# Will this change to a Trainium2 kernel pass its check?

The kernel runs 3 model parts in a row (nomic, lumina, bloom560) on the 8 cores of one Trainium2 chip. It is written with Tile and Bass and kept as a source tree under src/, which a build step joins into one file. The check builds it, runs it in the instruction-level simulator with the race detector on, and compares the outputs with a reference. The source before the change passes.

## The change

~~~diff
--- a/src/common/norms.py
+++ b/src/common/norms.py
@@ -1,9 +1,9 @@
 from src.common.rsqrt import rsqrt
 from src.common.types import ALU
-def moments(env, mv, stats, x, chunk):
-    nc, n = env.nc, x.shape[1] // chunk
-    for i in range(n):
-        nc.vector.bn_stats(stats[:, 6 * i : 6 * i + 6], x[:, i * chunk : (i + 1) * chunk])
+def moments(env, mv, stats, pieces):
+    nc, n = env.nc, len(pieces)
+    for i, x in enumerate(pieces):
+        nc.vector.bn_stats(stats[:, 6 * i : 6 * i + 6], x)
     nc.vector.bn_aggr(mv, stats[:, 0 : 6 * n].rearrange("p (n s) -> p n s", s=6))
 def inverse_std(env, rstd, var, tmp, eps):
     rsqrt(env, rstd, var, 1.0, eps, tmp)
--- a/src/lumina/mix.py
+++ b/src/lumina/mix.py
@@ -2,7 +2,7 @@
 from src.common.small import columns
 from src.common.types import ALU, BF, F32, P
 from src.lumina import plan
-from src.lumina.config import D, EPS, HEADS, KC, NT
+from src.lumina.config import EPS, HEADS, KC, NT
 def send(env):
     mix, s = env.sb("l.mix"), env.sb("l.send")
     env.nc.gpsimd.memset(s[64:P, :, 1, :], 0.0)
@@ -13,26 +13,33 @@
             pe.transpose(env, t[:, i, :], mix[:, i, lo:hi])
         pe.copy(env, "act" if a else "dve", s[0:n, :, a, :], t[:])
     env.exchange.scatter((env.sb("l.recv")[:], s[:], "R p S a c -> S p a R c"), quiet=True)
+def scale_weights(env):
+    mod2 = env.stream.take("l.mod2")
+    for i in range(6):
+        w = env.stream.take(f"l.wo{i}")
+        for q in range(2):
+            env.nc.vector.tensor_tensor(out=w[:, q, :], in0=w[:, q, :], in1=mod2[:], op=ALU.mult)
 def project(env, beside):
-    nc, r, third, wide = env.nc, env.sb("l.recv"), env.sb("l.third"), env.stream.take("l.wide")
+    nc, r, third, wide, x = env.nc, env.sb("l.recv"), env.sb("l.third"), env.stream.take("l.wide"), env.sb("n.ym")
     for h in range(2):
         nc.scalar.dma_start(out=third[64 * h : 64 * (h + 1)], in_=r[0:64, 1, h::2, :])
     y = env.ps(plan.PROJ, [P, 3, 512], F32, "l.proj")
+    for at, src in ((0, x[:, 0:512]), (512, x[:, 512:768]), (768, x[:, 0:256]), (1024, x[:, 256:768])):
+        n = src.shape[1]
+        nc.tensor.matmul(y[:, at // 512, at % 512 : at % 512 + n], lhsT=env.consts.ident[:], rhs=src, start=at != 768, stop=False, skip_group_check=True)
     pieces = [r[:, 0, i, :] for i in range(8)] + [third[:, i, :] for i in range(4)]
     for i, lhsT in enumerate(pieces):
         w = env.stream.take(f"l.wo{i // 2}")
         for j in range(3):
-            nc.tensor.matmul(y[:, j, :], lhsT=lhsT, rhs=w[:, i % 2, j * 512 : (j + 1) * 512], start=i == 0, stop=i == 11)
+            nc.tensor.matmul(y[:, j, :], lhsT=lhsT, rhs=w[:, i % 2, j * 512 : (j + 1) * 512], start=False, stop=i == 11, skip_group_check=True)
         if i % 2:
             env.stream.done(f"l.wo{i // 2}")
-    x1, t, h = env.sb("l.x1"), env.arena.fresh("l.ln"), env.sb("l.h")
-    nc.vector.tensor_tensor(out=t[:], in0=y[:].rearrange("p a b -> p (a b)"), in1=wide[:, 0, :], op=ALU.mult)
-    x = env.sb("n.ym")[:].unsqueeze(1).to_broadcast([P, 2, D // 2])
-    nc.vector.tensor_tensor(out=x1[:].rearrange("p (a b) -> p a b", a=2), in0=t[:].rearrange("p (a b) -> p a b", a=2), in1=x, op=ALU.add)
-    c = columns(env)
-    norms.moments(env, c[:, 24:26], c[:, 0:18], x1[:], 512)
+    x1, t, h, c = env.sb("l.x1"), env.arena.fresh("l.ln"), env.sb("l.h"), columns(env)
+    for j in range(3):
+        pe.copy(env, "act", x1[:, j * 512 : (j + 1) * 512], y[:, j, :])
+    norms.moments(env, c[:, 24:26], c[:, 0:18], [x1[:, j * 512 : (j + 1) * 512] for j in range(3)])
     norms.inverse_std(env, c[:, 26:27], c[:, 25:26], c[:, 27:28], EPS)
-    norms.affine(env, h[:], x1[:], c[:, 24:25], c[:, 26:27], wide[:, 2, :], wide[:, 1, :], t[:])
+    norms.affine(env, h[:], x1[:], c[:, 24:25], c[:, 26:27], wide[:, 1, :], wide[:, 0, :], t[:])
     beside()
     for i in range(2):
         ps = env.ps(plan.ROWT, [P, KC // 2, P], BF, "l.rowt")
--- a/src/lumina/plan.py
+++ b/src/lumina/plan.py
@@ -22,7 +22,8 @@
         Buffer("l.mod0", [P, KC], BF, N_MIX, L_QKV),
         Buffer("l.modrows", [MODS * KC, P], BF, N_FFN, N_FFN),
         Buffer("l.modf", [P, MODS * KC], F32, N_MIX, N_FFN),
-        Buffer("l.wide", [P, 3, D], BF, L_MIX, L_MIX),
+        Buffer("l.mod2", [P, D], BF, L_ATT, L_MIX),
+        Buffer("l.wide", [P, 2, D], BF, L_MIX, L_MIX),
         Buffer("l.mod5", [P, D], BF, L_MIX, L_OUT),
         Buffer("l.wf", [P, KZ, w], BF, N_MIX, L_QKV),
         Buffer("l.brow", [1, w], BF, N_MIX, L_QKV),
@@ -80,16 +81,16 @@
         out.append(Load(f"l.wo{4 + i}", [P, 2, D], BF, parts))
     mods = env.nc.dram_tensor("l_mods", [MODS * KC, P], BF)
     flat = mods[:, :].rearrange("(m c) p -> m (c p)", m=MODS)
-    wide = [(lambda t, m=m: t[:, m - 2, :], flat[m, :].partition_broadcast(P)) for m in range(2, 5)]
-    wide = [Load("l.wide", [P, 3, D], BF, wide, buffer="l.wide", reads=[mods[:, :]])]
-    five = [(lambda t: t[:], flat[5, :].partition_broadcast(P))]
-    wide.append(Load("l.mod5", [P, D], BF, five, buffer="l.mod5", reads=[mods[:, :]]))
+    spread = lambda name, shape, parts: Load(name, shape, BF, parts, buffer=name, reads=[mods[:, :]])
+    row = lambda m: flat[m, :].partition_broadcast(P)
+    two, five = (spread(f"l.mod{m}", [P, D], [(lambda t: t[:], row(m))]) for m in (2, 5))
+    wide = spread("l.wide", [P, 2, D], [(lambda t, m=m: t[:, m - 3, :], row(m)) for m in (3, 4)])
     blocks = [block_loads(env, i) for i in range(BLOCKS)]
     use = blocks[0][0:2] + blocks[1][0:2] + blocks[0][2:]
     for i in range(2, len(blocks)):
         use += blocks[i][0:2] + blocks[i - 1][2:]
     use += blocks[-1][2:]
-    use[4:4] = cache + wide
+    use[4:4] = [two] + cache + [wide, five]
     for i, ld in beside:
         at = use.index(blocks[i][0]) if i < BLOCKS else use.index(blocks[-1][2])
         use[at:at] = [ld]
--- a/src/nomic/ffn.py
+++ b/src/nomic/ffn.py
@@ -2,6 +2,7 @@
 from src.common.types import F32, P
 from src.nomic import plan
 from src.nomic.config import BLOCK, EXTRA, HIDDEN, KC, MAIN
+from src.nomic.rows import residual
 BLOCKS, N = HIDDEN // BLOCK, BLOCK // P
 def up(env, pipe, b):
     hT, hid, w = env.sb("n.hT"), env.sb("n.hid"), env.stream.take(f"n.gu{b}")
@@ -14,10 +15,13 @@
 def down(env):
     hid, last = env.sb("n.hid"), HIDDEN // P - 1
     y = env.ps(plan.DOWN_MAIN, [MAIN, 2, 512], F32, "n.dm")
+    for j in range(2):
+        lhsT, rhs = residual(env, env.sb("n.hm"), j)
+        env.nc.tensor.matmul(y[:, j, 0:384], lhsT=lhsT, rhs=rhs, start=True, stop=False)
     for k in range(last + 1):
         w = env.stream.take(f"n.down{k // 4}")
         for j in range(2):
-            env.nc.tensor.matmul(y[:, j, 0:384], lhsT=hid[:, k, :], rhs=w[:, k % 4, j * 384 : (j + 1) * 384], start=k == 0, stop=k == last)
+            env.nc.tensor.matmul(y[:, j, 0:384], lhsT=hid[:, k, :], rhs=w[:, k % 4, j * 384 : (j + 1) * 384], start=False, stop=k == last)
     return y
 def up_extra(env, q):
     hT, hid = env.sb("n.hxT"), env.sb("n.hidx")
--- a/src/nomic/finish.py
+++ b/src/nomic/finish.py
@@ -6,7 +6,7 @@
 W = D // segments.PARTS
 def hand_over(env, eps, dest):
     y, z, zT, t = env.sb("n.ym"), env.sb("n.z"), env.sb("n.zT"), columns(env)
-    norms.moments(env, t[:, 24:26], t[:, 0:12], y[:], 384)
+    norms.moments(env, t[:, 24:26], t[:, 0:12], [y[:, j * 384 : (j + 1) * 384] for j in range(2)])
     norms.inverse_std(env, t[:, 26:27], t[:, 25:26], t[:, 27:28], eps)
     norms.standardize(env, z[:], y[:], t[:, 24:25], t[:, 26:27])
     ps = env.ps(plan.ZT, [P, KC, P], BF, "n.ztp")
--- a/src/nomic/mix.py
+++ b/src/nomic/mix.py
@@ -22,8 +22,8 @@
     wo, hm = env.stream.take("n.wo"), env.sb("n.hm")
     y = env.ps(plan.PROJ_MAIN, [MAIN, 2, 512], F32, "n.pm")
     for j in range(2):
-        pe.accumulate(env, y[:, j, 0:384], pairs(env.sb("n.recvm"), wo, slice(j * 384, (j + 1) * 384)))
-    rows.main_norm(env, y, env.sb("n.xmain")[:], hm[:], 0)
+        pe.accumulate(env, y[:, j, 0:384], [rows.residual(env, env.sb("n.xmain"), j)] + pairs(env.sb("n.recvm"), wo, slice(j * 384, (j + 1) * 384)))
+    rows.main_norm(env, y, hm[:], 0)
     beside()
     t = env.ps(plan.ROWT, [P, KC, MAIN], BF, "n.rowt")
     for k in range(KC):
--- a/src/nomic/rows.py
+++ b/src/nomic/rows.py
@@ -4,17 +4,19 @@
 from src.nomic import plan
 from src.nomic.config import EPS
 H = segments.HEIGHT
-def main_norm(env, y, x, out, i):
+def residual(env, x, j):
+    return env.consts.ident[:], x[:, j * 384 : (j + 1) * 384]
+def main_norm(env, y, out, i):
     s, t, vec = env.arena.fresh("n.ln"), columns(env), env.sb("n.vec")
     split = lambda v: v.rearrange("p (j c) -> p j c", j=2)
-    env.nc.vector.tensor_tensor(out=split(s[:]), in0=y[:, :, 0:384], in1=split(x), op=ALU.add)
-    norms.moments(env, t[:, 24:26], t[:, 0:12], s[:], 384)
+    norms.moments(env, t[:, 24:26], t[:, 0:12], [y[:, j, 0:384] for j in range(2)])
     norms.inverse_std(env, t[:, 26:27], t[:, 25:26], t[:, 27:28], EPS)
-    norms.affine(env, out, s[:], t[:, 24:25], t[:, 26:27], vec[:, i, :], vec[:, i + 1, :])
+    gain, bias = (split(vec[:, k, :]) for k in (i, i + 1))
+    norms.affine(env, split(out), y[:, :, 0:384], t[:, 24:25], t[:, 26:27], gain, bias, split(s[:]))
 def extra_norm(env, y, x, out, i):
     s, t, vec = env.arena.fresh("n.lnx"), columns(env)[0:H], env.sb("n.vecx")
     env.nc.vector.tensor_tensor(out=s[:], in0=y, in1=x, op=ALU.add)
-    norms.moments(env, t[:, 24:26], t[:, 0:6], s[:], 256)
+    norms.moments(env, t[:, 24:26], t[:, 0:6], [s[:]])
     segments.share_moments(env, env.ps(plan.SHARE, [H, 2], F32, "n.share")[:], t[:, 24:26], t[:, 28:29])
     norms.inverse_std(env, t[:, 26:27], t[:, 25:26], t[:, 27:28], EPS)
     norms.affine(env, out, s[:], t[:, 24:25], t[:, 26:27], vec[:, i, :], vec[:, i + 1, :])
--- a/src/schedule.py
+++ b/src/schedule.py
@@ -73,7 +73,7 @@
     for b in range(nffn.BLOCKS):
         nffn.up(env, pipe, b)
         beside_nomic(env, b)
-    rows.main_norm(env, nffn.down(env), env.sb("n.hm")[:], env.sb("n.ym")[:], 2)
+    rows.main_norm(env, nffn.down(env), env.sb("n.ym")[:], 2)
     nfinish.hand_over(env, lconfig.EPS, env.sb("l.z"))
     for q in range(1, 4):
         nffn.up_extra(env, q)
@@ -94,13 +94,14 @@
 def lumina(env):
     att = attention.Attention(env, "l.", lconfig.NT, lconfig.NR, lconfig.HEADS, lplan.ATT, env.sb("l.mix"), 4)
     lqkv.run(env, att)
-    env.stream.allow("b.k", "b.v")
+    env.stream.allow("l.mod2", "b.k", "b.v")
     cache.start(env)
     nfinish.store(env)
     att.run()
     lmix.send(env)
     env.stream.allow("l.wide", "l.mod5")
     env.stream.pause()
+    lmix.scale_weights(env)
     cache.tables(env)
     pe.warm(env, lplan.WARM, 26, "l.warm")
     lmix.project(env, lambda: [cache.flip_keys(env, b) for b in range(16)])
~~~

## Review

The diff replaces the multiplication by wide[:, 0, :] after the projection with weights scaled in place by the new tile l.mod2, and takes streamed tiles in scale_weights before project takes them again. Where are take, allow, pause, done and the stream itself defined and called in src/?

~~~text
$ grep -rnE 'stream|def (take|allow|pause|done)|class ' src
src/bloom560/tokens.py:15:    env.exchange.gather((env.sb("b.msgs")[:], msg[:], p), (env.sb("b.x1s")[:], env.sb("b.x1own")[:], p), stream="bloom", quiet=True)
src/bloom560/tokens.py:30:    env.exchange.gather((env.sb("b.parts")[:], part[:].rearrange("p k b -> p (k b)"), "R p c -> S p R c"), stream="bloom", quiet=True)
src/bloom560/plan.py:4:from src.common.stream import Load
src/bloom560/ffn.py:11:    w = [env.stream.take(f"b.wo{i}") for i in range(2)]
src/bloom560/ffn.py:16:        env.stream.done(f"b.wo{i}")
src/bloom560/ffn.py:22:    w = env.stream.take("b.up")
src/bloom560/ffn.py:26:    env.stream.done("b.up")
src/bloom560/ffn.py:37:    w = env.stream.take("b.down")
src/bloom560/ffn.py:41:    env.stream.done("b.down")
src/bloom560/ffn.py:43:    env.exchange.gather((env.sb("b.parts")[:], part[:].rearrange("p k b -> p (k b)"), "R p c -> S p R c"), stream="bloom", quiet=True)
src/bloom560/cache.py:35:    return env.stream.take("b.k")[:, b].rearrange("p h c e -> p (h c e)").rearrange("p (c k) -> p c k", c=C)
src/bloom560/cache.py:40:            pe.transpose(env, t[h * 64 : (h + 1) * 64, c, :], env.stream.take("b.k")[:, b, h, c, :])
src/bloom560/cache.py:43:    flat = (env.stream.take(n)[:].rearrange("p b h c e -> p (b h c e)") for n in ("b.k", "b.v"))
src/bloom560/attend.py:28:    nc, v, pT, d, mix = env.nc, env.stream.take("b.v"), env.sb("b.pT"), env.sb("b.d"), env.sb("b.mix")
src/bloom560/attend.py:40:    env.exchange.gather((env.sb("b.mixall")[:], mix[:], "R p b -> S p R b"), stream="bloom", quiet=True)
src/bloom560/qkv.py:6:    nc, h, qkv, w = env.nc, env.sb("b.h"), env.sb("b.qkv"), env.stream.take("b.wqkv")
src/bloom560/qkv.py:10:    env.stream.done("b.wqkv")
src/schedule.py:13:from src.common.stream import Stream
src/schedule.py:54:        env.stream = Stream(env, loads, "ring")
src/schedule.py:55:        env.stream.pump()
src/schedule.py:97:    env.stream.allow("b.k", "b.v")
src/schedule.py:102:    env.stream.allow("l.wide", "l.mod5")
src/schedule.py:103:    env.stream.pause()
src/schedule.py:110:    steps = [None] * 7 + chain.steps(env, lambda n: env.stream.take(f"l.{n}0"))
src/schedule.py:121:                env.stream.done(n)
src/common/arena.py:5:class Buffer:
src/common/arena.py:38:class Arena:
src/common/stream.py:3:class Load:
src/common/stream.py:30:class Stream:
src/common/stream.py:36:        self.sems = [env.tc.alloc_semaphore(f"stream{i}") for i in range(LANES)]
src/common/stream.py:48:        section(self.env, self.env.nc.sync, sem, "stream_" + ld.name, t, [(dst(t), src) for dst, src in ld.parts], hold, ld.reads)
src/common/stream.py:49:    def allow(self, *names):
src/common/stream.py:55:    def pause(self):
src/common/stream.py:61:    def take(self, name):
src/common/stream.py:64:    def done(self, name):
src/common/order.py:1:class Spread:
src/common/consts.py:6:class Consts:
src/common/env.py:1:class Env:
src/common/env.py:4:        self.arena = self.stream = self.exchange = self.consts = self.pid = self.mods = None
src/common/attention.py:20:class Attention:
(79 lines in all)
~~~

The grep puts class Stream at src/common/stream.py:30, with take at 61 and done at 64, and the changed allow call at src/schedule.py:97. How does the stream release loads, on which lanes and semaphores, and does take wait for the load?

~~~text
$ cat -n src/common/stream.py | sed -n '1,75p'
1	from src.common.types import size_of
2	LANES = 10
3	class Load:
4	    def __init__(self, name, shape, dtype, parts, buffer=None, pad=0, reads=()):
5	        self.name, self.shape, self.dtype, self.parts, self.buffer, self.reads = name, list(shape), dtype, parts, buffer, reads
6	        self.size = -(-size_of(shape, dtype) // 64) * 64 + pad
7	def place_in_ring(loads, size):
8	    at, laps, spans = 0, [], []
9	    for ld in loads:
10	        if ld.buffer:
11	            spans.append((0, 0))
12	            laps.append((0, []))
13	            continue
14	        if at + ld.size > size:
15	            at = 0
16	        over = [i for i, (a, b) in enumerate(spans) if a < at + ld.size and at < b]
17	        spans.append((at, at + ld.size))
18	        laps.append((at, over))
19	        at += ld.size
20	    return laps
21	def section(env, queue, sem, name, tile, moves, hold=None, reads=()):
22	    listed = [tile, *reads] + ([] if hold is None else [hold])
23	    with env.tc.tile_critical(name=name.replace(".", "_"), done={(sem, 16 * len(moves)): listed}):
24	        if hold is not None:
25	            queue.keepalive_nop([queue.lower_ap(hold)])
26	        for dst, src in moves:
27	            queue.dma_start(out=dst, in_=src).then_inc(sem, 16)
28	def at_once(env, queue, name, tile, moves):
29	    section(env, queue, env.tc.alloc_semaphore(name.replace(".", "_")), name, tile, moves)
30	class Stream:
31	    def __init__(self, env, loads, ring):
32	        self.env, self.loads, self.ring = env, loads, ring
33	        self.place = place_in_ring(loads, env.arena.plan[ring].total)
34	        self.index = {ld.name: i for i, ld in enumerate(loads)}
35	        self.tiles, self.finished, self.holds, self.allowed, self.issued, self.paused = {}, set(), {}, set(), 0, False
36	        self.sems = [env.tc.alloc_semaphore(f"stream{i}") for i in range(LANES)]
37	    def pump(self):
38	        while self.issued < len(self.loads):
39	            ld, (at, over) = self.loads[self.issued], self.place[self.issued]
40	            if self.paused or (ld.buffer and ld.name not in self.allowed) or any(i not in self.finished for i in over):
41	                return
42	            t = self.env.sb(ld.buffer) if ld.buffer else self.env.arena.bytes_at(self.ring, at, ld.shape, ld.dtype)
43	            self._issue(ld, t, self.sems[self.issued % LANES])
44	            self.tiles[ld.name] = t
45	            self.issued += 1
46	    def _issue(self, ld, t, sem):
47	        hold = self.holds.get(ld.name)
48	        section(self.env, self.env.nc.sync, sem, "stream_" + ld.name, t, [(dst(t), src) for dst, src in ld.parts], hold, ld.reads)
49	    def allow(self, *names):
50	        self.allowed |= set(names)
51	        self.pump()
52	    def hold_next(self, tile):
53	        if self.issued < len(self.loads):
54	            self.holds[self.loads[self.issued].name] = tile
55	    def pause(self):
56	        self.paused = True
57	    def resume(self, tile):
58	        self.paused = False
59	        self.hold_next(tile)
60	        self.pump()
61	    def take(self, name):
62	        assert name in self.tiles, f"{name} is not under way: the ring is at {self.loads[self.issued].name}"
63	        return self.tiles[name]
64	    def done(self, name):
65	        self.finished.add(self.index[name])
66	        self.tiles.pop(name)
67	        self.pump()
~~~

take is a lookup in a table, each load gets lane issued % 10, one blocked load stops all loads behind it, and done lets later loads reuse the ring. Where do l.mod2, l.wide and the l.wo loads stand in the list, and what are the stage bounds in src/lumina/plan.py, which the diff edits?

~~~text
$ cat -n src/lumina/plan.py | sed -n '1,80p'
1	import concourse.bass as bass
2	from src.common import attention
3	from src.common.arena import Buffer
4	from src.common.stages import L_ATT, L_FFN, L_MIX, L_OUT, L_QKV, N_FFN, N_LOAD, N_MIX, N_OUT
5	from src.common.stream import Load
6	from src.common.types import BF, F32, P
7	from src.lumina.config import BLOCK, BLOCKS, D, HEADS, HIDDEN, KC, KZ, MODS, NR, NT
8	COND, MOD, BIAS, WIDE, WARM = (7, 1, 1), (0, 1, 1), (4, 2, 1), (6, 1, 1), (5, 1, 1)
9	QKV, TR0 = (0, 2, 2), (6, 1, 2)
10	ATT = {"s0": ((0, 1, 3), (3, 1, 3)), "s": ((0, 1, 1), (1, 1, 1)), "st": (2, 2, 2), "pv": (6, 2, 1), "tr": (0, 1, 1), "tr0": TR0}
11	MIXT = (6, 1, 2)
12	PROJ, ROWT = (0, 3, 1), (3, 1, 2)
13	GATE, UP, DOWN = (0, 1, 1), (1, 1, 1), (2, 3, 1)
14	def buffers(last):
15	    w = 3 * HEADS * 64
16	    return attention.buffers("l.", NT, NR, HEADS, L_QKV, L_ATT) + [
17	        Buffer("l.cond", [P, 64], BF, N_LOAD, N_MIX),
18	        Buffer("l.rows", [KC, 2, P], BF, N_LOAD, N_MIX),
19	        Buffer("l.mod", [P, 9], F32, N_LOAD, N_MIX),
20	        Buffer("l.modall", [P, 8, 9], F32, N_LOAD, L_FFN),
21	        Buffer("l.identf", [P, P], F32, N_LOAD, L_MIX),
22	        Buffer("l.mod0", [P, KC], BF, N_MIX, L_QKV),
23	        Buffer("l.modrows", [MODS * KC, P], BF, N_FFN, N_FFN),
24	        Buffer("l.modf", [P, MODS * KC], F32, N_MIX, N_FFN),
25	        Buffer("l.wide", [P, 3, D], BF, L_MIX, L_MIX),
26	        Buffer("l.mod5", [P, D], BF, L_MIX, L_OUT),
27	        Buffer("l.wf", [P, KZ, w], BF, N_MIX, L_QKV),
28	        Buffer("l.brow", [1, w], BF, N_MIX, L_QKV),
29	        Buffer("l.fold", [P, w], BF, N_MIX, N_FFN, copies=2),
30	        Buffer("l.angles", [P, 2, NR, 32], BF, N_LOAD, N_FFN),
31	        Buffer("l.gains", [P, 2, 64], BF, N_LOAD, N_FFN),
32	        Buffer("l.cc", [P, NR, 2, 64], BF, N_MIX, L_QKV),
33	        Buffer("l.ss", [P, NR, 2, 64], BF, N_MIX, L_QKV),
34	        Buffer("l.z", [P, 8, KZ, P], BF, N_OUT, L_QKV),
35	        Buffer("l.raw", [P, 2, 2, HEADS, 64], BF, L_QKV, L_QKV, copies=3),
36	        Buffer("l.sq", [P, 2, 2, HEADS, 64], BF, L_QKV, L_QKV, copies=2),
37	        Buffer("l.rope", [P, 4, HEADS, 64], BF, L_QKV, L_QKV, copies=4),
38	        Buffer("l.mix", [P, NT, HEADS * 64], BF, L_ATT, L_MIX),
39	        Buffer("l.send", [P, 8, 2, P], BF, L_ATT, L_MIX),
40	        Buffer("l.recv", [P, 2, 8, P], BF, L_ATT, L_MIX),
41	        Buffer("l.third", [P, 4, P], BF, L_MIX, L_MIX),
42	        Buffer("l.x1", [P, D], F32, L_MIX, L_OUT),
43	        Buffer("l.h", [P, D], BF, L_MIX, L_MIX),
44	        Buffer("l.ln", [P, D], F32, L_MIX, L_MIX),
45	        Buffer("l.lnf", [P, D // 3], F32, L_OUT, L_OUT, copies=2),
46	        Buffer("l.hT", [P, 2, KC, P], BF, L_ATT, L_FFN),
47	        Buffer("l.hTown", [P, 1, KC, P], BF, L_MIX, L_FFN),
48	        Buffer("l.hidT", [P, BLOCK // P, 2, P], BF, L_FFN, L_FFN, copies=2),
49	        Buffer("l.th", [P, 2, 2, P], BF, L_FFN, L_FFN, copies=2),
50	        Buffer("l.tmp", [P, 2, 2, P], F32, L_FFN, L_FFN, copies=2),
51	        Buffer("l.acc", [P, D], F32, L_FFN, L_OUT, copies=2),
52	        Buffer("l.give", [P, D], BF, L_FFN, L_OUT),
53	        Buffer("l.got", [P, D], BF, L_ATT, L_OUT),
54	        Buffer("l.y", [P, D], BF, L_OUT, last),
55	    ]
56	def chunks(w, row, n):
57	    return w[row : row + n * P, :].rearrange("(k p) c -> p k c", p=P)
58	def early_loads(ins):
59	    mod = ins["lumina_w_mod"]
60	    out = [Load(f"l.wmod{i}", [P, 2, 9 * P], BF, [(lambda t: t[:], chunks(mod, 2 * i * P, 2))]) for i in range(KC // 2)]
61	    parts = []
62	    for i, n in enumerate(("k", "q", "v")):
63	        parts.append((lambda t, i=i: t[:, :, i * 192 : (i + 1) * 192], chunks(ins["lumina_w_" + n], 0, KC)))
64	    return out + [Load("l.wqkv", [P, KC, 3 * HEADS * 64], BF, parts)]
65	def block_loads(env, i):
66	    at = (env.pid % 2) * (HIDDEN // 2) + ((env.pid // 2 + i) % BLOCKS) * BLOCK
67	    out = []
68	    for n in ("gate", "up"):
69	        src = env.ins["lumina_w_" + n][:, bass.ds(at, BLOCK)].rearrange("(k p) c -> p k c", p=P)
70	        out.append(Load(f"l.{n}{i}", [P, KC, BLOCK], BF, [(lambda t: t[:], src)]))
71	    src = env.ins["lumina_w_down"][bass.ds(at, BLOCK), :].rearrange("(k p) c -> p k c", p=P)
72	    return out + [Load(f"l.down{i}", [P, 4, D], BF, [(lambda t: t[:], src)])]
73	def loads(env, cache, beside):
74	    wo = env.ins["lumina_w_o"].rearrange("(r q) c -> q r c", q=HEADS * 64)
75	    out = []
76	    for i in range(4):
77	        out.append(Load(f"l.wo{i}", [P, 2, D], BF, [(lambda t: t[:], wo[0:P, 2 * i : 2 * i + 2])]))
78	    for i in range(2):
79	        parts = [(lambda t, h=h: t[64 * h : 64 * (h + 1)], wo[P:, 4 * i + h : 4 * i + 4 : 2]) for h in range(2)]
80	        out.append(Load(f"l.wo{4 + i}", [P, 2, D], BF, parts))
~~~

The list of l.wo and cache loads is assembled further down in src/lumina/plan.py, as the hunk at line 80 shows. Which loads stand before position 4 and behind the cache loads, with how many parts each?

~~~text
$ cat -n src/lumina/plan.py | sed -n '60,115p'
60	    out = [Load(f"l.wmod{i}", [P, 2, 9 * P], BF, [(lambda t: t[:], chunks(mod, 2 * i * P, 2))]) for i in range(KC // 2)]
61	    parts = []
62	    for i, n in enumerate(("k", "q", "v")):
63	        parts.append((lambda t, i=i: t[:, :, i * 192 : (i + 1) * 192], chunks(ins["lumina_w_" + n], 0, KC)))
64	    return out + [Load("l.wqkv", [P, KC, 3 * HEADS * 64], BF, parts)]
65	def block_loads(env, i):
66	    at = (env.pid % 2) * (HIDDEN // 2) + ((env.pid // 2 + i) % BLOCKS) * BLOCK
67	    out = []
68	    for n in ("gate", "up"):
69	        src = env.ins["lumina_w_" + n][:, bass.ds(at, BLOCK)].rearrange("(k p) c -> p k c", p=P)
70	        out.append(Load(f"l.{n}{i}", [P, KC, BLOCK], BF, [(lambda t: t[:], src)]))
71	    src = env.ins["lumina_w_down"][bass.ds(at, BLOCK), :].rearrange("(k p) c -> p k c", p=P)
72	    return out + [Load(f"l.down{i}", [P, 4, D], BF, [(lambda t: t[:], src)])]
73	def loads(env, cache, beside):
74	    wo = env.ins["lumina_w_o"].rearrange("(r q) c -> q r c", q=HEADS * 64)
75	    out = []
76	    for i in range(4):
77	        out.append(Load(f"l.wo{i}", [P, 2, D], BF, [(lambda t: t[:], wo[0:P, 2 * i : 2 * i + 2])]))
78	    for i in range(2):
79	        parts = [(lambda t, h=h: t[64 * h : 64 * (h + 1)], wo[P:, 4 * i + h : 4 * i + 4 : 2]) for h in range(2)]
80	        out.append(Load(f"l.wo{4 + i}", [P, 2, D], BF, parts))
81	    mods = env.nc.dram_tensor("l_mods", [MODS * KC, P], BF)
82	    flat = mods[:, :].rearrange("(m c) p -> m (c p)", m=MODS)
83	    wide = [(lambda t, m=m: t[:, m - 2, :], flat[m, :].partition_broadcast(P)) for m in range(2, 5)]
84	    wide = [Load("l.wide", [P, 3, D], BF, wide, buffer="l.wide", reads=[mods[:, :]])]
85	    five = [(lambda t: t[:], flat[5, :].partition_broadcast(P))]
86	    wide.append(Load("l.mod5", [P, D], BF, five, buffer="l.mod5", reads=[mods[:, :]]))
87	    blocks = [block_loads(env, i) for i in range(BLOCKS)]
88	    use = blocks[0][0:2] + blocks[1][0:2] + blocks[0][2:]
89	    for i in range(2, len(blocks)):
90	        use += blocks[i][0:2] + blocks[i - 1][2:]
91	    use += blocks[-1][2:]
92	    use[4:4] = cache + wide
93	    for i, ld in beside:
94	        at = use.index(blocks[i][0]) if i < BLOCKS else use.index(blocks[-1][2])
95	        use[at:at] = [ld]
96	    return mods, out + use
~~~

The list that loads returns begins with l.wo0 to l.wo5, and use begins with two gate/up pairs; l.mod2 enters at position 4 of use, before cache. l.proj has banks 0 to 2, one copy. Open: lane sharing, bank 1 start flags, operand dtypes, life of n.ym, and n.dm opened before n.hid. What banks and stages do the nomic tiles in the diff have?

~~~text
$ cat -n src/nomic/plan.py | sed -n '1,60p'
1	from src.common import attention, segments
2	from src.common.arena import Buffer
3	from src.common.stages import L_MIX, L_QKV, N_ATT, N_FFN, N_LOAD, N_MIX, N_OUT, N_QKV
4	from src.common.stream import Load
5	from src.common.types import BF, F32, P
6	from src.nomic.config import BLOCK, D, EXTRA, GROUPS, HEADS, HIDDEN, KC, MAIN, NR, NT, ROWS
7	QKV, XT, TR0, WARM = (0, 2, 2), (4, 1, 2), (6, 1, 2), (7, 1, 1)
8	ATT = {"s0": ((0, 1, 2), (2, 2, 2)), "s": ((0, 1, 1), (1, 2, 1)), "st": (3, 2, 2), "pv": (7, 1, 1), "tr": (0, 1, 1), "tr0": TR0}
9	MIXT = (5, 1, 2)
10	PROJ_MAIN, PROJ_EXTRA, ROWT, SHARE = (0, 2, 1), (7, 1, 1), (2, 1, 1), (6, 1, 1)
11	GATE, UP, DOWN_MAIN = (0, 1, 2), (2, 1, 2), (4, 2, 1)
12	ZT = (6, 1, 1)
13	X_EARLY, X_LATE, X_DOWN = ((6, 1, 1), (7, 1, 1)), ((0, 1, 2), (2, 1, 2)), (4, 1, 1)
14	WO_PAD = 1536
15	def buffers():
16	    seg = [segments.HEIGHT, D // segments.PARTS]
17	    return attention.buffers("n.", NT, NR, HEADS, N_QKV, N_ATT) + [
18	        Buffer("n.xin", [P, NR, D], BF, N_LOAD, N_QKV),
19	        Buffer("n.xT", [P, KC, ROWS], BF, N_LOAD, N_QKV),
20	        Buffer("n.xmain", [P, D], BF, N_LOAD, N_MIX),
21	        Buffer("n.xextra", seg, BF, N_LOAD, N_FFN),
22	        Buffer("n.angles", [P, 2, NT, 32], BF, N_LOAD, N_QKV, copies=2),
23	        Buffer("n.cc", [P, NR, 64], BF, N_LOAD, N_QKV),
24	        Buffer("n.ss", [P, NR, 64], BF, N_LOAD, N_QKV),
25	        Buffer("n.rope", [P, HEADS, 64], BF, N_QKV, N_QKV, copies=4),
26	        Buffer("n.wkv", [P, KC, 2 * HEADS * 64], BF, N_LOAD, N_QKV),
27	        Buffer("n.wq", [P, KC, HEADS * 64], BF, N_LOAD, N_QKV),
28	        Buffer("n.mix", [P, NT, HEADS * 64], BF, N_ATT, N_MIX),
29	        Buffer("n.sendm", [P, 8, 2, 64], BF, N_ATT, N_MIX),
30	        Buffer("n.sendx", [P, 8, 2, 16], BF, N_ATT, N_MIX),
31	        Buffer("n.recvm", [P, 2, 8, 64], BF, N_LOAD, N_MIX),
32	        Buffer("n.recvx", [P, 2, 8, 16], BF, N_LOAD, N_FFN),
33	        Buffer("n.vec", [P, 4, D], BF, N_LOAD, N_OUT),
34	        Buffer("n.vecx", [seg[0], 4, seg[1]], BF, N_LOAD, L_QKV),
35	        Buffer("n.hm", [P, D], BF, N_MIX, N_OUT),
36	        Buffer("n.hx", seg, BF, N_FFN, L_QKV),
37	        Buffer("n.ln", [P, D], F32, N_MIX, N_OUT),
38	        Buffer("n.lnx", seg, F32, N_FFN, L_QKV),
39	        Buffer("n.hT", [P, KC, MAIN], BF, N_MIX, N_FFN),
40	        Buffer("n.hxT", [P, KC, EXTRA], BF, N_FFN, L_QKV),
41	        Buffer("n.hid", [P, HIDDEN // P, MAIN], BF, N_FFN, N_FFN),
42	        Buffer("n.hidx", [P, HIDDEN // P, EXTRA], BF, N_FFN, L_QKV),
43	        Buffer("n.th", [P, 3, MAIN], BF, N_FFN, L_QKV, copies=2),
44	        Buffer("n.tmp", [P, 3, MAIN], F32, N_FFN, L_QKV, copies=2),
45	        Buffer("n.ym", [P, D], BF, N_OUT, L_MIX),
46	        Buffer("n.yx", seg, BF, L_QKV, L_QKV),
47	        Buffer("n.z", [P, D], BF, N_OUT, N_OUT),
48	        Buffer("n.zT", [P, KC, P], BF, N_OUT, N_OUT),
49	    ]
50	def chunks(w, row, n):
51	    return w[row : row + n * P, :].rearrange("(k p) c -> p k c", p=P)
52	def loads(ins):
53	    wo = ins["nomic_w_o"].rearrange("(g r) c -> r g c", r=HEADS * 64)
54	    out = [Load("n.wo", [P, 2 * GROUPS, D], BF, [(lambda t: t[:, 0:GROUPS, :], wo[0:P]), (lambda t: t[0:64, GROUPS:, :], wo[P:])], pad=WO_PAD)]
55	    for b in range(HIDDEN // BLOCK):
56	        parts = []
57	        for i, w in enumerate(("nomic_w_gate", "nomic_w_up")):
58	            parts.append((lambda t, i=i: t[:, i], chunks(ins[w], 0, KC)[:, :, b * BLOCK : (b + 1) * BLOCK]))
59	        out.append(Load(f"n.gu{b}", [P, 2, KC, BLOCK], BF, parts))
60	    for b in range(HIDDEN // 512):
~~~

The lives of l.mod2 and of the tiles it follows depend on when each stage starts and on the order of calls in src/schedule.py, which the diff edits. In which order are down, up, allow, attention, cache and project called?

~~~text
$ cat -n src/schedule.py | sed -n '28,107p'
28	from src.nomic import qkv as nqkv
29	from src.nomic import rows
30	from src.nomic.config import HEADS, NR, NT
31	LIMIT = 206 * 1024
32	BY_HAND = {mybir.EngineType.PE, mybir.EngineType.DVE, mybir.EngineType.Activation}
33	RING = 96 * 1024
34	def run(env):
35	    with ExitStack() as stack:
36	        buffers = consts.buffers(LAST) + small.buffers(LAST) + segments.buffers(LAST) + attention.shared(HEADS, nconfig.ROWS, lconfig.ROWS, L_ATT) + [Buffer("ring", [P, RING // 2], BF, 0, LAST)]
37	        buffers += nplan.buffers() + lplan.buffers(LAST) + bplan.buffers()
38	        env.arena = Arena(stack, env.tc, buffers, LIMIT)
39	        with env.tc.manual_schedule(engines={mybir.EngineType.Pool}):
40	            env.pid = env.nc.partition_id()
41	            env.consts = Consts(env)
42	        attention.clear(env)
43	        env.exchange = Exchange(env)
44	        ins = env.ins
45	        att = attention.Attention(env, "n.", NT, NR, HEADS, nplan.ATT, env.sb("n.mix"), NT)
46	        nload.start(env)
47	        segments.start(env)
48	        modulate.start(env)
49	        nload.start_rows(env)
50	        fold.tables_start(env)
51	        make_identity(env.nc, env.sb("l.identf")[:])
52	        env.mods, rest = lplan.loads(env, bplan.cache_loads(ins), bplan.loads(ins))
53	        loads = lplan.early_loads(ins) + nplan.loads(ins) + rest
54	        env.stream = Stream(env, loads, "ring")
55	        env.stream.pump()
56	        with env.tc.manual_schedule(engines=BY_HAND):
57	            nomic(env, att)
58	            lumina(env)
59	def nomic(env, att):
60	    pe.warm(env, nplan.WARM, 12, "n.warm")
61	    nqkv.run(env, att)
62	    modulate.condition(env)
63	    att.run()
64	    nmix.send(env)
65	    modulate.own_part(env)
66	    fold.tables(env)
67	    fold.prepare(env)
68	    for c in range(lconfig.KZ):
69	        fold.weights(env, c)
70	    pe.warm(env, nplan.WARM, 12, "n.warm")
71	    nmix.project(env, lambda: beside_norm(env))
72	    pipe = Pipeline(env, "nffn")
73	    for b in range(nffn.BLOCKS):
74	        nffn.up(env, pipe, b)
75	        beside_nomic(env, b)
76	    rows.main_norm(env, nffn.down(env), env.sb("n.hm")[:], env.sb("n.ym")[:], 2)
77	    nfinish.hand_over(env, lconfig.EPS, env.sb("l.z"))
78	    for q in range(1, 4):
79	        nffn.up_extra(env, q)
80	    y = nffn.down_extra(env)
81	    pe.warm(env, nplan.WARM, 34, "n.warm")
82	    rows.extra_norm(env, y[:], env.sb("n.hx")[:], env.sb("n.yx")[:], 2)
83	def beside_norm(env):
84	    fold.bias(env)
85	    pe.warm(env, nplan.WARM, 6, "n.warm")
86	def beside_nomic(env, b):
87	    if b == 0:
88	        nmix.project_extra(env)
89	    if b == 2:
90	        nmix.flip_extra(env)
91	    if b == 4:
92	        modulate.widen(env, env.mods)
93	        nffn.up_extra(env, 0)
94	def lumina(env):
95	    att = attention.Attention(env, "l.", lconfig.NT, lconfig.NR, lconfig.HEADS, lplan.ATT, env.sb("l.mix"), 4)
96	    lqkv.run(env, att)
97	    env.stream.allow("b.k", "b.v")
98	    cache.start(env)
99	    nfinish.store(env)
100	    att.run()
101	    lmix.send(env)
102	    env.stream.allow("l.wide", "l.mod5")
103	    env.stream.pause()
104	    cache.tables(env)
105	    pe.warm(env, lplan.WARM, 26, "l.warm")
106	    lmix.project(env, lambda: [cache.flip_keys(env, b) for b in range(16)])
107	    tokens.send(env)
~~~

Printed lines give n.dm banks 4 and 5, n.ym, n.hm and n.xmain as BF, n.ym alive N_OUT to L_MIX and n.hm to N_OUT. down follows the up loop, which is given a Pipeline. How does the Pipeline order the engines, and could a matmul placed after the last up step meet one of its waits or counts?

~~~text
$ cat -n src/common/pipeline.py | sed -n '1,50p'
1	from src.common.types import ACT, ALU
2	class Pipeline:
3	    def __init__(self, env, name):
4	        self.env, self.name, self.serial = env, name, 0
5	        self.pe, self.act, self.dve = (env.tc.alloc_semaphore(f"{name}_{e}") for e in ("pe", "act", "dve"))
6	    def section(self, done):
7	        self.serial += 1
8	        return self.env.tc.tile_critical(name=f"{self.name}{self.serial}", done=done)
9	    def products(self, groups):
10	        mm = None
11	        for out, pairs in groups:
12	            for i, (lhsT, rhs) in enumerate(pairs):
13	                mm = self.env.nc.tensor.matmul(out, lhsT=lhsT, rhs=rhs, start=i == 0, stop=i == len(pairs) - 1)
14	        mm.then_inc(self.pe, 1)
15	    def gated(self, out, gate, up, th, tmp, gates, ups, used):
16	        nc, (out, part) = self.env.nc, out
17	        shaped = lambda t: t[tuple(slice(0, n) for n in part.shape)]
18	        th_, tmp_, n = shaped(th), shaped(tmp), (self.pe, self.act, self.dve)
19	        done = {(n[0], 2): [t[:] for t in used], (n[1], 1): [th[:], gate[:]], (n[2], 2): [gate[:], up[:], th[:], tmp[:], out[:]]}
20	        with self.section(done):
21	            self.products(gates)
22	            self.products(ups)
23	            nc.scalar.wait_ge(n[0], 1)
24	            nc.scalar.activation(out=th_, in_=gate[:], func=ACT.Tanh, scale=0.5).then_inc(n[1], 1)
25	            nc.vector.wait_ge(n[1], 1)
26	            nc.vector.scalar_tensor_tensor(out=tmp_, in0=th_, scalar=1.0, in1=gate[:], op0=ALU.add, op1=ALU.mult).then_inc(n[2], 1)
27	            nc.vector.wait_ge(n[0], 2)
28	            nc.vector.wait_ge(n[2], 1)
29	            nc.vector.scalar_tensor_tensor(out=part, in0=tmp_, scalar=0.5, in1=up[:], op0=ALU.mult, op1=ALU.mult).then_inc(n[2], 1)
30	    def added(self, acc, ps, groups, used):
31	        nc, flat = self.env.nc, ps[:].rearrange("p a b -> p (a b)")
32	        with self.section({(self.pe, 1): [t[:] for t in used], (self.dve, 1): [ps[:], acc[:]]}):
33	            self.products(groups)
34	            nc.vector.wait_ge(self.pe, 1)
35	            nc.vector.tensor_tensor(out=acc[:], in0=acc[:], in1=flat, op=ALU.add).then_inc(self.dve, 1)
~~~

The bank 1 question depends on what the start flag does to a bank when a second region of it is begun with start=False. Where do lib/concourse and docs describe start, zero regions or skip_group_check?

~~~text
$ grep -rnE 'skip_group_check|zero_region|pending.?zero|accumulation group|zero region' lib/concourse
(library or docs, not printed)
~~~

The library grep pointed to lib/concourse/numerics/pe.py:38 for PSUM adds, and to einsum.py:718-739, which uses the flag; src/common/pipeline.py:15-29 showed sections reusing counts from zero. What do docs say of start=True and PSUM banks, and of done semaphores that tile_critical uses again?

~~~text
$ grep -rnE 'start=(True|False)|start flag|tile_critical|2 ?KB zero|has_written|skip_group|same semaphore' docs
(library or docs, not printed)
~~~

Docs 02-psum.md lines 105-157 show that one start=True matmul clears the bits of the whole bank in the 32-partition quadrants that it writes, and that start=False then overwrites where a bit is clear, which fits bank 1; 02-tile.md:118-140 treats done semaphores. When does a section reusing a done semaphore start, and what stands behind the ten lanes of src/common/stream.py:36?

~~~text
$ cat -n docs/trainium-docs/programming-models/02-tile.md | sed -n '116,180p'
(library or docs, not printed)
~~~

The new l.mod2 starts at L_ATT and l.wide shrinks, so every Buffer may be placed anew; the first grep put class Buffer at src/common/arena.py:5 and Arena at line 38. How are offsets chosen, and which stages may share bytes?

~~~text
$ cat -n src/common/arena.py | sed -n '1,80p'
1	import random
2	from bisect import insort
3	from src.common.types import BANK, size_of
4	ALIGN = 64
5	class Buffer:
6	    def __init__(self, name, shape, dtype, first, last, copies=1):
7	        self.name, self.shape, self.dtype, self.first, self.last, self.copies = name, list(shape), dtype, first, last, copies
8	        self.size = -(-size_of(shape, dtype) // ALIGN) * ALIGN
9	        self.offset = None
10	    @property
11	    def total(self):
12	        return self.size * self.copies
13	    def overlaps(self, other):
14	        return self.first <= other.last and other.first <= self.last
15	def first_fit(order):
16	    placed, top = [], 0
17	    for b in order:
18	        at = 0
19	        for start, p in placed:
20	            if p.overlaps(b):
21	                if at + b.total <= start:
22	                    break
23	                at = max(at, start + p.total)
24	        insort(placed, (at, b), key=lambda x: x[0])
25	        top = max(top, at + b.total)
26	    return top, placed
27	def pack(buffers, limit, tries=300):
28	    rng, best = random.Random(1), None
29	    for i in range(tries):
30	        order = sorted(buffers, key=lambda b: -b.total * (rng.uniform(0.3, 1) if i else 1))
31	        best = min(best or (1 << 30, None), first_fit(order), key=lambda x: x[0])
32	        if best[0] <= limit:
33	            break
34	    assert best[0] <= limit, f"SBUF plan needs {best[0]} bytes of {limit}"
35	    for at, b in best[1]:
36	        b.offset = at
37	    return best[0]
38	class Arena:
39	    def __init__(self, stack, tc, buffers, limit):
40	        self.used = pack(buffers, limit)
41	        self.plan = {b.name: b for b in buffers}
42	        assert len(self.plan) == len(buffers), "two buffers have one name"
43	        self.sbuf = stack.enter_context(tc.sbuf_pool(name="arena", bufs=1))
44	        self.psum = stack.enter_context(tc.psum_pool(name="banks", bufs=1))
45	        self.turn, self.kept, self.serial = {}, {}, 0
46	    def fresh(self, name, copy=0, shape=None, dtype=None):
47	        b = self.plan[name]
48	        self.serial += 1
49	        return self.sbuf.tile(shape or b.shape, dtype or b.dtype, name=f"{name.replace('.', '_')}_{self.serial}", offset=b.offset + copy * b.size)
50	    def one(self, name, copy=0):
51	        if (name, copy) not in self.kept:
52	            self.kept[name, copy] = self.fresh(name, copy)
53	        return self.kept[name, copy]
54	    def next(self, name):
55	        i = self.turn.get(name, 0)
56	        self.turn[name] = (i + 1) % self.plan[name].copies
57	        return self.fresh(name, i)
58	    def bytes_at(self, name, offset, shape, dtype):
59	        b = self.plan[name]
60	        assert offset + size_of(shape, dtype) <= b.total, (name, offset, shape)
61	        self.serial += 1
62	        return self.sbuf.tile(shape, dtype, name=f"{name.replace('.', '_')}_{self.serial}", offset=b.offset + offset)
63	    def bank(self, role, shape, dtype, tag):
64	        first, banks, tiles = role
65	        i = self.turn.get(role, 0)
66	        self.turn[role] = (i + 1) % tiles
67	        assert size_of(shape, dtype) <= banks * BANK, (tag, shape)
68	        self.serial += 1
69	        return self.psum.tile(shape, dtype, name=f"{tag.replace('.', '_')}_{self.serial}", offset=(first + i * banks) * BANK)
~~~

arena.py:13-26 shares bytes only between disjoint stage spans, and 02-tile.md:157 makes a repeated lane wait its turn. l.mod2 is placed at line 97, ahead of nfinish.store at 99; n.yx ends at L_QKV. Where is n.yx used, what do pairs return, and which dtype has ident?

~~~text
$ grep -rnE 'n\.yx|n\.hx"|n\.vecx|nc\.(vector|scalar|gpsimd).*(rstd|gain|scale=|mean)|def (affine|standardize|pairs|accumulate|store|copy)|ident\b.*=|Buffer\("[a-z.]*ident|return \[.*for|Buffer\(.*L_(QKV|ATT)(, copies=.)?\),?$|for i, \(lhsT, rhs\)' src
src/bloom560/tokens.py:8:    nc, msg, x1, ident = env.nc, env.sb("b.msg"), env.sb("l.x1"), env.sb("l.identf")
src/bloom560/ffn.py:32:    nc.scalar.activation(out=t, in_=t, func=ACT.Tanh, scale=ROOT)
src/bloom560/ffn.py:54:def store(env):
src/bloom560/cache.py:23:    dist, sel, stack, ident = env.sb("b.alibi"), env.sb("b.sel"), env.sb("b.stack"), env.consts.ident
src/bloom560/cache.py:31:    nc.vector.tensor_tensor(out=stack[:], in0=ident[0:ROWS, 0:B], in1=ident[0:ROWS, B:ROWS], op=ALU.add)
src/bloom560/cache.py:44:    return [x[:, 0 : 4 * 1536].rearrange("p (o c) -> p o c", o=4) for x in flat]
src/bloom560/attend.py:18:    nc.scalar.activation(out=s[:], in_=s[:], func=ACT.Exp, bias=top, scale=1.0, accum_out=total)
src/schedule.py:82:    rows.extra_norm(env, y[:], env.sb("n.hx")[:], env.sb("n.yx")[:], 2)
src/common/consts.py:5:    return [Buffer("c.ident", [P, P], BF, 0, last), Buffer("c.ones", [P, P], BF, 0, last), Buffer("c.wide", [P, 512], BF, 0, last)]
src/common/consts.py:9:        self.ident, self.ones, self.wide = env.sb("c.ident"), env.sb("c.ones"), env.sb("c.wide")
src/common/attention.py:10:    return [Buffer(f"att.{n}", [P, heads, w], BF, 0, last) for n, w in (("kT", keys), ("qT", queries), ("qA", queries))]
src/common/attention.py:65:        env.nc.scalar.activation(out=pt[:].rearrange("p (j n) -> p j n", j=2), in_=st[:, :, 0:n], func=ACT.Exp, scale=0.125)
src/common/glu.py:4:    nc.scalar.activation(out=th, in_=gate, func=ACT.Tanh, scale=0.5)
src/common/pe.py:5:def accumulate(env, out, pairs):
src/common/pe.py:7:    for i, (lhsT, rhs) in enumerate(pairs):
src/common/pe.py:9:def copy(env, engine, out, in_):
src/common/pipeline.py:12:            for i, (lhsT, rhs) in enumerate(pairs):
src/common/pipeline.py:24:            nc.scalar.activation(out=th_, in_=gate[:], func=ACT.Tanh, scale=0.5).then_inc(n[1], 1)
src/common/norms.py:10:def standardize(env, out, x, mean, rstd):
src/common/norms.py:11:    env.nc.vector.tensor_scalar(out=out, in0=x, scalar1=mean, scalar2=rstd, op0=ALU.subtract, op1=ALU.mult)
src/common/norms.py:12:def affine(env, out, x, mean, rstd, gain, bias, tmp=None):
src/common/segments.py:8:    nc, m, ident = env.nc, env.sb("c.share"), env.consts.ident
src/common/segments.py:11:        nc.vector.tensor_tensor(out=cols, in0=ident[0:HEIGHT, 0:32], in1=ident[0:HEIGHT, 32:64], op=ALU.add)
src/common/segments.py:12:        nc.vector.tensor_tensor(out=cols, in0=cols, in1=ident[0:HEIGHT, 64:96], op=ALU.add)
src/common/segments.py:16:    for i, (lhsT, rhs) in enumerate(pairs):
src/nomic/mix.py:18:def pairs(recv, wo, cols):
src/nomic/mix.py:20:    return [(of(a, k, g), wo[0:k, a * GROUPS + g, cols]) for g in range(GROUPS) for a, k in ((0, P), (1, 64))]
src/nomic/mix.py:33:    wo, hx = env.stream.take("n.wo"), env.sb("n.hx")
src/nomic/mix.py:39:    hx = env.sb("n.hx")
src/nomic/rows.py:15:    s, t, vec = env.arena.fresh("n.lnx"), columns(env)[0:H], env.sb("n.vecx")
src/nomic/plan.py:34:        Buffer("n.vecx", [seg[0], 4, seg[1]], BF, N_LOAD, L_QKV),
src/nomic/plan.py:36:        Buffer("n.hx", seg, BF, N_FFN, L_QKV),
src/nomic/plan.py:38:        Buffer("n.lnx", seg, F32, N_FFN, L_QKV),
src/nomic/plan.py:40:        Buffer("n.hxT", [P, KC, EXTRA], BF, N_FFN, L_QKV),
src/nomic/plan.py:42:        Buffer("n.hidx", [P, HIDDEN // P, EXTRA], BF, N_FFN, L_QKV),
src/nomic/plan.py:43:        Buffer("n.th", [P, 3, MAIN], BF, N_FFN, L_QKV, copies=2),
src/nomic/plan.py:44:        Buffer("n.tmp", [P, 3, MAIN], F32, N_FFN, L_QKV, copies=2),
src/nomic/plan.py:46:        Buffer("n.yx", seg, BF, L_QKV, L_QKV),
src/nomic/finish.py:17:def store(env):
src/nomic/finish.py:21:    env.exchange.gather((am[:, :, :], env.sb("n.ym")[:], "R p c -> S p R c"), (ax[:, :, :], env.sb("n.yx")[:], "R p c -> S p R c"))
(55 lines in all)
~~~

The last grep showed ident as BF, pairs returning a list, and nfinish.store reading n.yx (finish.py:21), a tile whose span ends at L_QKV. The body of affine and the bytes of l.mod2 and n.yx were not shown. Both stay open, as does whether the plan still fits. Does the changed kernel pass the check?

## Verdict

1. The change adds residuals by identity matmul, scales l.wo0 to l.wo5 by l.mod2 before l.proj, and starts l.mod2 at L_ATT.
2. Bank 1 of l.proj: start=True at column 512 clears the whole bank's bits; start=False at 768 then overwrites (docs 02-psum.md:105-157). The four pieces cover all 1536 columns. Closed.
3. Operands: ident (consts.py:5), n.ym, n.hm and n.xmain are BF and live long enough (nomic/plan.py:20, 35, 45); pairs returns a list (nomic/mix.py:20). Closed.
4. Lanes: l.mod2 shifts later loads by one of ten lanes. stream.py:23 lists the tile under done; increments on a reused lane wait for the earlier count and the DVE scaling waits for its load (02-tile.md:153-157). Closed.
5. Issue: l.mod2 precedes cache and is allowed at line 97, before the pause. l.wide keeps m=3 and m=4 at 0 and 1, matching the affine call. Closed.
6. n.dm, banks 4 and 5, is opened after the up loop as before; sections of pipeline.py:19-29 list their tiles. No new wait cycle was seen.
7. Weighs most, open: l.mod2 is allocated before store reads n.yx (schedule.py:99, finish.py:21), while arena.py:13-26 allows the two spans to share bytes. n.yx is small, so an overlap is less likely than not. Packing under LIMIT and the body of affine are open too; both likely hold. The kernel likely passes.

Forecast: passes.

## The check

~~~text
tile_stack_nomic_lumina_bloom560.py: 44 modules, 1690 lines
Relative error of output 0 in the simulator: 3.608e-03
Relative error of output 1 in the simulator: 4.318e-03
Relative error of output 2 in the simulator: 5.940e-03
1 passed
~~~

## What the pass rests on

The check passed with relative errors 3.608e-03, 4.318e-03 and 5.940e-03, so the forecast held; the run did not show why. The start flag of the piece at column 768 is the candidate for what the pass rests on. Where exactly are l.proj's matmuls, and do other lines begin them?

~~~text
$ grep -rnE start= src/lumina/mix.py
29:        nc.tensor.matmul(y[:, at // 512, at % 512 : at % 512 + n], lhsT=env.consts.ident[:], rhs=src, start=at != 768, stop=False, skip_group_check=True)
34:            nc.tensor.matmul(y[:, j, :], lhsT=lhsT, rhs=w[:, i % 2, j * 512 : (j + 1) * 512], start=False, stop=i == 11, skip_group_check=True)
~~~

The question is what the simulator does with columns 512 to 767 once a second start=True lands in the same bank, and docs 02-psum.md lines 105-157 are the page that the earlier grep named. What becomes of the data of the first group at the next start=False?

~~~text
$ cat -n docs/trainium-docs/memories/02-psum.md | sed -n '105,160p'
(library or docs, not printed)
~~~

src/lumina/mix.py:29 sets start by at != 768, and line 34 adds the weight products with start=False. The page, 02-psum.md lines 124-157, says a second start=True in a bank clears its bits in the 32-partition quadrants that the matmul writes, and the next start=False matmul overwrites where a bit is clear. Does the simulator lose the residual of columns 512 to 767 when the piece at 768 also starts the bank?

The condition start=at != 768 in src/lumina/mix.py:29 leaves bank 1 of l.proj with a single start=True, at column 512. With start=True also at column 768, the bank's has_written bits of columns 512 to 767 are cleared. The first weight product of line 34, with start=False over the whole bank, then overwrites these 256 columns instead of adding, so they lose the residual from n.ym. No wait changes, so the kernel should run to its end and give wrong values in the Lumina output and likely in what follows it.

~~~diff
--- a/src/lumina/mix.py
+++ b/src/lumina/mix.py
@@ -26,7 +26,7 @@
     y = env.ps(plan.PROJ, [P, 3, 512], F32, "l.proj")
     for at, src in ((0, x[:, 0:512]), (512, x[:, 512:768]), (768, x[:, 0:256]), (1024, x[:, 256:768])):
         n = src.shape[1]
-        nc.tensor.matmul(y[:, at // 512, at % 512 : at % 512 + n], lhsT=env.consts.ident[:], rhs=src, start=at != 768, stop=False, skip_group_check=True)
+        nc.tensor.matmul(y[:, at // 512, at % 512 : at % 512 + n], lhsT=env.consts.ident[:], rhs=src, start=True, stop=False, skip_group_check=True)
     pieces = [r[:, 0, i, :] for i in range(8)] + [third[:, i, :] for i in range(4)]
     for i, lhsT in enumerate(pieces):
         w = env.stream.take(f"l.wo{i // 2}")
~~~

Wrong values: the build and the race detector should stay quiet, output 0 should keep its error of 3.608e-03, and output 1 should miss the tolerance because columns 512 to 767 of l.proj lack the residual; output 2 is likely wrong too.

~~~text
tile_stack_nomic_lumina_bloom560.py: 44 modules, 1690 lines
Relative error of output 0 in the simulator: 3.608e-03
Relative error of output 1 in the simulator: 4.100e-01
Relative error of output 2 in the simulator: 5.457e-01
E   AssertionError: relative error 4.099946e-01 > 2e-2 in output 1
E   assert 0.40999455795036954 < 0.02
1 failed
~~~

## Why

In src/lumina/mix.py:29 two identity matmuls put the residual from n.ym into bank 1 of l.proj: columns 512 to 767 with start=True, then columns 768 to 1023 with start=False; line 34 adds the weight products with start=False. With start=True at column 768 too, output 0 kept 3.608e-03, while output 1 rose from 4.318e-03 to 4.100e-01 and output 2 from 5.940e-03 to 5.457e-01. That fits cleared bits in columns 512 to 767, where the first weight product then overwrites the residual, though the run compared whole outputs only. It does not test the placement of l.mod2 against n.yx. In both passing versions each bank of l.proj had one start=True, ahead of its other matmuls; the version with a second one in bank 1, while a partial sum stood there, failed.

Read before the verdict: src/common/stream.py:1-75, src/lumina/plan.py:1-80, src/lumina/plan.py:60-115, src/nomic/plan.py:1-60, src/schedule.py:28-107, src/common/pipeline.py:1-50, docs/trainium-docs/programming-models/02-tile.md:116-180, src/common/arena.py:1-80.
